# Will this change to a Trainium2 kernel pass its check?

The kernel runs 3 model parts in a row (retnet, t5enc, opt) on the 8 cores of one Trainium2 chip. It is written with Tile and Bass and kept as a source tree under src/, which a build step joins into one file. The check builds it, runs it in the instruction-level simulator with the race detector on, and compares the outputs with a reference. The source before the change passes.

## The change

~~~diff
--- a/src/retnet/layer.py
+++ b/src/retnet/layer.py
@@ -17,6 +17,7 @@
         env.stream.start()
         env.vectors.turn()
         self.angle_rows, self.angles, self.fade, self.res, self.turned = angle_rows, None, None, {}, {}
+        self.scaled = {}
         self.keys, self.values = [], []
     def place(self, c):
         return Place(c, c.index, c.index)
@@ -38,6 +39,7 @@
             start.append(tables.start_fade(env) if not start else None)
         extras = [lambda: residual_of(first), fade, lambda: residual_of(second), fade, lambda: env.consts.more(env)]
         yield from self.turn(second, BETWEEN, extras)
+        self.scaled_angles(second)
         for _ in env.vectors.groups[1:]:
             env.vectors.turn()
             yield BETWEEN
@@ -54,15 +56,20 @@
             if extras:
                 extras.pop(0)()
             yield wait
-        self.angles = self.angles or tables.angles(env, self.angle_rows)
-        cos, sin = tables.scaled_angles(env, self.angles[c], stats.along_rows(env, scale, c), c)
-        self.turned[c] = h, scale, cos, sin
+        self.turned[c] = h, scale
+    def scaled_angles(self, c):
+        if c not in self.scaled:
+            env = self.env
+            self.angles = self.angles or tables.angles(env, self.angle_rows)
+            along = stats.along_rows(env, self.turned[c][1], c)
+            self.scaled[c] = tables.scaled_angles(env, self.angles[c], along, c)
+        return self.scaled[c]
     def line(self, c, hand_over):
         env, place = self.env, self.place(c)
         yield lambda: len(self.keys) == c.index and c in self.turned
-        h, scale, cos, sin = self.turned[c]
+        h, scale = self.turned[c]
         env.before_send(56)
-        q, k, val, gate = yield from qkvg.run(env, h, scale, cos, sin, c)
+        q, k, val, gate = yield from qkvg.run(env, h, scale, lambda: self.scaled_angles(c), c)
         self.keys.append(k)
         self.values.append(val)
         env.before_send(12)
--- a/src/retnet/qkvg.py
+++ b/src/retnet/qkvg.py
@@ -3,7 +3,7 @@
 from src.common.linear import accumulate, tiles_by_token
 from src.common.weights import Rows
 from src.retnet import config
-def turned(env, name, area, h, cos, sin, chunk):
+def turned(env, name, area, h, angles, chunk):
     nc, n = env.nc, chunk.size
     yield from env.stream.wait([name])
     weight = env.stream.get(name)
@@ -13,6 +13,7 @@
         pairs = [(weight[:, k, first : config.DK : 2], h[:, k, :]) for k in range(KT)]
         accumulate(env, banks[-1][:, 0:n], pairs)
     even, odd = banks
+    cos, sin = angles()
     out = env.tile(f"{area}_{chunk.index}", [P, 2, n], BF)
     for i, (a, b, op) in enumerate(((even, odd, ALU.subtract), (odd, even, ALU.add))):
         left, right = env.tile("ret_turn", [P, n], F32), env.tile("ret_turn", [P, n], F32)
@@ -33,9 +34,9 @@
     yield from tiles_by_token(env, "lin", tokens, weight, config.DV, chunk.blocks, evacuate)
     env.stream.done(*weight.names)
     return out
-def run(env, h, scale, cos, sin, chunk):
-    q = yield from turned(env, "ret.q.0", "ret_q", h, cos, sin, chunk)
-    k = yield from turned(env, "ret.k.0", "ret_k", h, cos, sin, chunk)
+def run(env, h, scale, angles, chunk):
+    q = yield from turned(env, "ret.q.0", "ret_q", h, angles, chunk)
+    k = yield from turned(env, "ret.k.0", "ret_k", h, angles, chunk)
     val = yield from by_token(env, "ret.v", "ret_val", h, scale, ACT.Copy, chunk)
     gate = yield from by_token(env, "ret.g", "ret_gate", h, scale, ACT.Silu, chunk)
     return q, k, val, gate
~~~

## Review

The change moves the building of the scaled angles of the retention layer from turn to a later call. The first question is how src/retnet/layer.py orders turn, line and the yields around them.

~~~text
$ cat -n src/retnet/layer.py | sed -n '1,80p'
1	from src.common import output, project, residual, stats
2	from src.common.dims import J, P
3	from src.common.env import BF
4	from src.common.exchange import Place
5	from src.retnet import config, inputs, mlp, qkvg, retention, tables
6	BETWEEN = 4000
7	class Layer:
8	    def __init__(self, env):
9	        self.env = env
10	        first, second = config.CHUNKS
11	        env.vectors.load(env.nc.sync)
12	        self.rows = {first: inputs.load_blocks(env, first)}
13	        env.stream.start(2)
14	        angle_rows = tables.load_angles(env)
15	        env.stream.start(2)
16	        self.rows[second] = inputs.load_blocks(env, second)
17	        env.stream.start()
18	        env.vectors.turn()
19	        self.angle_rows, self.angles, self.fade, self.res, self.turned = angle_rows, None, None, {}, {}
20	        self.keys, self.values = [], []
21	    def place(self, c):
22	        return Place(c, c.index, c.index)
23	    def inputs(self):
24	        env = self.env
25	        env.before_send(0)
26	        first, second = config.CHUNKS
27	        yield from self.turn(first, 0, ())
28	        core = env.nc.gpsimd.partition_id()
29	        own = {c: inputs.load_own(env, c, core) for c in config.CHUNKS}
30	        for _ in env.vectors.groups[1:]:
31	            env.vectors.load(env.nc.gpsimd)
32	        yield 2 * BETWEEN
33	        def residual_of(c):
34	            self.res[c] = inputs.own_features(env, c, own[c])
35	        def fade(start=[]):
36	            if start:
37	                self.fade = tables.finish_fade(env, start[0])
38	            start.append(tables.start_fade(env) if not start else None)
39	        extras = [lambda: residual_of(first), fade, lambda: residual_of(second), fade, lambda: env.consts.more(env)]
40	        yield from self.turn(second, BETWEEN, extras)
41	        for _ in env.vectors.groups[1:]:
42	            env.vectors.turn()
43	            yield BETWEEN
44	    def turn(self, c, between, extras):
45	        env, extras = self.env, list(extras)
46	        h = env.exchange.feature_view(self.place(c))
47	        steps = inputs.turn(env, h, c, self.rows[c], between)
48	        while True:
49	            try:
50	                wait = next(steps)
51	            except StopIteration as end:
52	                scale = end.value
53	                break
54	            if extras:
55	                extras.pop(0)()
56	            yield wait
57	        self.angles = self.angles or tables.angles(env, self.angle_rows)
58	        cos, sin = tables.scaled_angles(env, self.angles[c], stats.along_rows(env, scale, c), c)
59	        self.turned[c] = h, scale, cos, sin
60	    def line(self, c, hand_over):
61	        env, place = self.env, self.place(c)
62	        yield lambda: len(self.keys) == c.index and c in self.turned
63	        h, scale, cos, sin = self.turned[c]
64	        env.before_send(56)
65	        q, k, val, gate = yield from qkvg.run(env, h, scale, cos, sin, c)
66	        self.keys.append(k)
67	        self.values.append(val)
68	        env.before_send(12)
69	        yield lambda: self.fade is not None and c in self.res
70	        mix = yield from retention.run(env, q, self.keys, self.values, gate, self.fade, c)
71	        res = self.res[c]
72	        arrivals = yield from project.partial(env, "ret.o", mix, 2, place, c)
73	        scale = yield from residual.add_and_send(env, place, arrivals, res, res, "ret.g_m", config.EPS, c)
74	        env.before_send(19)
75	        arrivals = yield from mlp.run(env, h, scale, place, c)
76	        out = env.tile(f"out_{c.index}", [P, J, c.size], BF)
77	        yield from residual.add(env, place, arrivals, res, out)
78	        hand_over(out)
79	        yield 20_000
80	        yield from output.deliver(env, out, c, 0, 20_000)
~~~

The change also passes a callable into turned in src/retnet/qkvg.py. The question is which PSUM banks and tiles are live there when the callable would run.

~~~text
$ cat -n src/retnet/qkvg.py | sed -n '1,60p'
1	from src.common.dims import KT, P
2	from src.common.env import ACT, ALU, BF, F32
3	from src.common.linear import accumulate, tiles_by_token
4	from src.common.weights import Rows
5	from src.retnet import config
6	def turned(env, name, area, h, cos, sin, chunk):
7	    nc, n = env.nc, chunk.size
8	    yield from env.stream.wait([name])
9	    weight = env.stream.get(name)
10	    banks = []
11	    for first in (0, 1):
12	        banks.append(env.bank("wide"))
13	        pairs = [(weight[:, k, first : config.DK : 2], h[:, k, :]) for k in range(KT)]
14	        accumulate(env, banks[-1][:, 0:n], pairs)
15	    even, odd = banks
16	    out = env.tile(f"{area}_{chunk.index}", [P, 2, n], BF)
17	    for i, (a, b, op) in enumerate(((even, odd, ALU.subtract), (odd, even, ALU.add))):
18	        left, right = env.tile("ret_turn", [P, n], F32), env.tile("ret_turn", [P, n], F32)
19	        nc.vector.tensor_tensor(left[:], a[:, 0:n], cos[:], ALU.mult)
20	        nc.vector.tensor_tensor(right[:], b[:, 0:n], sin[:], ALU.mult)
21	        nc.vector.tensor_tensor(out[:, i, :], left[:], right[:], op)
22	    env.stream.done(name)
23	    yield 0
24	    return out
25	def by_token(env, name, area, h, scale, func, chunk):
26	    weight = Rows(env.stream, name, KT, 8)
27	    out = env.tile(f"{area}_{chunk.index}", [P, len(chunk.blocks), config.DV], BF)
28	    def evacuate(i, block, bank):
29	        if func != ACT.Copy:
30	            env.other_table()
31	        env.nc.scalar.activation(out[:, i, :], bank, func, scale=scale[:, i : i + 1])
32	    tokens = lambda block: [h[:, k, block.here] for k in range(KT)]
33	    yield from tiles_by_token(env, "lin", tokens, weight, config.DV, chunk.blocks, evacuate)
34	    env.stream.done(*weight.names)
35	    return out
36	def run(env, h, scale, cos, sin, chunk):
37	    q = yield from turned(env, "ret.q.0", "ret_q", h, cos, sin, chunk)
38	    k = yield from turned(env, "ret.k.0", "ret_k", h, cos, sin, chunk)
39	    val = yield from by_token(env, "ret.v", "ret_val", h, scale, ACT.Copy, chunk)
40	    gate = yield from by_token(env, "ret.g", "ret_gate", h, scale, ACT.Silu, chunk)
41	    return q, k, val, gate
~~~

The helper functions that the change moves are scaled_angles, angles and along_rows. The question is in which files and lines they are defined and called.

~~~text
$ grep -rnE 'scaled_angles|def angles|along_rows|ret_turn|tables\.|angle_rows' src
src/retnet/layer.py:14:        angle_rows = tables.load_angles(env)
src/retnet/layer.py:19:        self.angle_rows, self.angles, self.fade, self.res, self.turned = angle_rows, None, None, {}, {}
src/retnet/layer.py:37:                self.fade = tables.finish_fade(env, start[0])
src/retnet/layer.py:38:            start.append(tables.start_fade(env) if not start else None)
src/retnet/layer.py:57:        self.angles = self.angles or tables.angles(env, self.angle_rows)
src/retnet/layer.py:58:        cos, sin = tables.scaled_angles(env, self.angles[c], stats.along_rows(env, scale, c), c)
src/retnet/tables.py:14:def angles(env, loaded):
src/retnet/tables.py:23:def scaled_angles(env, tables, along, chunk):
src/retnet/mlp.py:15:        bank, pre = env.bank("lin"), env.tile("ret_turn", [P, n], F32)
src/retnet/plan.py:24:    Shared([("ret_turn", 1536, 3)], [("x_junk", 4096, 1)], [("fade_gap", 3072, 1)]),
src/retnet/qkvg.py:18:        left, right = env.tile("ret_turn", [P, n], F32), env.tile("ret_turn", [P, n], F32)
src/common/stats.py:5:def along_rows(env, column, chunk):
~~~

Line 24 of src/retnet/plan.py shares one region among ret_turn, x_junk and fade_gap; angles runs at layer.py line 57. The question is which tiles tables.py allocates.

~~~text
$ cat -n src/retnet/tables.py | sed -n '1,80p'
1	from src.common.dims import P
2	from src.common.env import ACT, ALU, BF, F32
3	from src.common.evac import copy
4	from src.common.transpose import transpose_blocks
5	from src.retnet import config
6	from concourse import mybir
7	BLOCKS = config.TOKENS // P
8	def load_angles(env):
9	    out = []
10	    for name in ("retnet_cos", "retnet_sin"):
11	        out.append(env.tile("trig_rows", [P, BLOCKS, P], BF))
12	        env.nc.sync.dma_start(out=out[-1][:], in_=env.ins[name].rearrange("(b p) f -> p b f", p=P))
13	    return out
14	def angles(env, loaded):
15	    out = {c: [] for c in config.CHUNKS}
16	    for rows in loaded:
17	        for c in config.CHUNKS:
18	            turned = transpose_blocks(env, "wide", [rows[:, b.start // P, :] for b in c.blocks])
19	            tile = env.tile(f"ret_angles_{c.index}", [P, c.size], BF)
20	            copy(env, tile[:].rearrange("p (b q) -> p b q", q=P), turned)
21	            out[c].append(tile)
22	    return out
23	def scaled_angles(env, tables, along, chunk):
24	    out = []
25	    for name, table in zip(("ret_cos", "ret_sin"), tables):
26	        tile = env.tile(f"{name}_{chunk.index}", [P, chunk.size], F32)
27	        env.nc.vector.tensor_tensor(tile[:], table[:], along, ALU.mult)
28	        out.append(tile)
29	    return out
30	def start_fade(env):
31	    nc = env.nc
32	    decay = env.tile("ret_bn", [P, 1], BF)
33	    nc.gpsimd.dma_start(out=decay[:], in_=env.ins["retnet_log_decay"][0:1].partition_broadcast(P))
34	    decay32 = env.tile("ret_bn", [P, 1], F32)
35	    nc.vector.tensor_copy(decay32[:], decay[:])
36	    gap = env.tile("fade_gap", [P, config.TOKENS], mybir.dt.int32)
37	    nc.gpsimd.iota(gap[:], pattern=[[1, config.TOKENS]], base=0, channel_multiplier=-1)
38	    out = env.tile("ret_fade", [P, config.TOKENS], F32)
39	    nc.vector.tensor_scalar(out[:], gap[:], 0.0, None, ALU.max)
40	    env.exp_table()
41	    nc.scalar.activation(out[:], out[:], ACT.Exp, scale=decay32[:])
42	    return out
43	def finish_fade(env, out):
44	    nc = env.nc
45	    nc.vector.tensor_scalar(out[:], out[:], config.KEY_SCALE, None, ALU.mult)
46	    nc.gpsimd.affine_select(
47	        out[:], out[:], pattern=[[1, config.TOKENS]], compare_op=ALU.is_ge, fill=0.0, base=0, channel_multiplier=-1
48	    )
49	    return out
~~~

One shared region was seen in src/retnet/plan.py. The question is how the areas for the angles and the scaled angles are placed, and what shares them.

~~~text
$ cat -n src/retnet/plan.py | sed -n '1,80p'
1	from src.common.arena import Shared
2	from src.common.dims import KT
3	from src.common.weights import by_rows, rows
4	def _line(c, blocks):
5	    return [
6	        Shared(
7	            [(f"ret_angles_{c}", 768, 2), (f"ret_cos_{c}", 1536, 1), (f"ret_sin_{c}", 1536, 1)],
8	            [(f"ret_faded_{c}", blocks * 768, 1)],
9	            [(f"ret_mixT_{c}", 3072, 1)],
10	        ),
11	        (f"ret_q_{c}", 1536, 1),
12	        (f"ret_k_{c}", 1536, 1),
13	        (f"ret_val_{c}", 3072, 1),
14	        (f"ret_gate_{c}", 3072, 1),
15	        Shared([(f"ret_mix_{c}", 2048, 3)], [(f"ret_hid_{c}", 3072, 1)], [(f"ret_own_{c}", 1536, 1)]),
16	        (f"ret_cols_{c}", 32, 4),
17	    ]
18	AREAS = [
19	    *_line(0, 3),
20	    Shared(_line(1, 6), [("trig_rows", 1536, 2)]),
21	    ("ret_fade", 3072, 1),
22	    ("ret_gated", 1024, 2),
23	    ("ret_bn", 32, 4),
24	    Shared([("ret_turn", 1536, 3)], [("x_junk", 4096, 1)], [("fade_gap", 3072, 1)]),
25	]
26	EARLY = [("x_rows", 4096, 3)]
27	def loads(ins):
28	    w = {k.removeprefix("retnet_w_"): v for k, v in ins.items() if k.startswith("retnet_w_")}
29	    return (
30	        by_rows("ret.q", w["q"], KT)
31	        + by_rows("ret.k", w["k"], KT)
32	        + by_rows("ret.v", w["v"], 8)
33	        + by_rows("ret.g", w["g"], 8)
34	        + by_rows("ret.o", w["o"], 2)
35	        + by_rows("ret.up", w["up"], 8)
36	        + by_rows("ret.down", w["down"], 2)
37	    )
38	def vectors(ins):
39	    return [(["ret.g_a"], rows(ins["retnet_g_a"]))], [(["ret.g_m"], rows(ins["retnet_g_m"]))]
~~~

angles makes four transposes in all, each with the area wide, and trig_rows shares its region with the whole chunk 1 line. The question is how src/common/arena.py picks slots and places shared alternatives.

~~~text
$ cat -n src/common/arena.py | sed -n '1,80p'
1	from concourse import mybir
2	from src.common.dims import BANK, P
3	class Area:
4	    def __init__(self, pool, base, slot, count):
5	        self.pool, self.base, self.slot, self.count, self.turn = pool, base, slot, count, 0
6	    def tile(self, shape, dtype, name):
7	        size = mybir.dt.size(dtype)
8	        for n in shape[1:]:
9	            size *= n
10	        assert size <= self.slot, (name, size, self.slot)
11	        at = self.base + self.turn % self.count * self.slot
12	        self.turn += 1
13	        return self.pool.tile(list(shape), dtype, name=name, offset=at)
14	class Arena:
15	    def __init__(self, tc, ctx, sbuf, banks):
16	        self.pool = pool = ctx.enter_context(tc.sbuf_pool(name="arena", bufs=1))
17	        psum = ctx.enter_context(tc.psum_pool(name="banks", bufs=1))
18	        self.sbuf = {k: Area(pool, *v) for k, v in sbuf.items()}
19	        self.banks = {k: Area(psum, first * BANK, width * BANK, n) for k, (first, width, n) in banks.items()}
20	    def tile(self, area, shape, dtype, name=None):
21	        return self.sbuf[area].tile(shape, dtype, name or area)
22	    def bank(self, area, shape=(P, 512), dtype=mybir.dt.float32, name=None):
23	        return self.banks[area].tile(shape, dtype, name or area)
24	class Shared:
25	    def __init__(self, *lists):
26	        self.lists = lists
27	def stack(base, *rows):
28	    out = {}
29	    for row in rows:
30	        if isinstance(row, Shared):
31	            stacks = [stack(base, *rows) for rows in row.lists]
32	            for areas, _ in stacks:
33	                out |= areas
34	            base = max(end for _, end in stacks)
35	            continue
36	        name, slot, count = row
37	        assert slot % 32 == 0, name
38	        out[name] = (base, slot, count)
39	        base += slot * count
40	    return out, base
~~~

Area.tile in arena.py rotates by turn. The question is how many slots each of the bank areas wide, small and lin has.

~~~text
$ grep -rnE '"(wide|small|lin|ret_scores|ret_mix|diag)"|BANKS|AREAS' src
src/main.py:33:        env = Env(tc, ctx, ins, outs, layout.SBUF, layout.BANKS)
src/retnet/inputs.py:24:            turned = transpose_blocks(env, "wide", [rows[:, q * P : (q + 1) * P] for q in range(k, k + HALF)])
src/retnet/inputs.py:41:        turned = transpose_blocks(env, "wide", [rows[:, j * P : (j + 1) * P] for j in range(J)])
src/retnet/tables.py:18:            turned = transpose_blocks(env, "wide", [rows[:, b.start // P, :] for b in c.blocks])
src/retnet/mlp.py:15:        bank, pre = env.bank("lin"), env.tile("ret_turn", [P, n], F32)
src/retnet/plan.py:18:AREAS = [
src/retnet/retention.py:16:        bank = env.bank("ret_scores")
src/retnet/retention.py:32:        bank = env.bank("ret_mix")
src/retnet/retention.py:43:        turned = transpose_blocks(env, "wide", [gated[:, e * P : (e + 1) * P] for e in range(config.KV_TILES)])
src/retnet/qkvg.py:12:        banks.append(env.bank("wide"))
src/retnet/qkvg.py:33:    yield from tiles_by_token(env, "lin", tokens, weight, config.DV, chunk.blocks, evacuate)
src/common/stats.py:6:    c, bank = env.consts, env.bank("small")
src/common/stats.py:8:        diag = env.tile("diag", [P, P], F32)
src/common/stats.py:14:    bank, row = env.bank("small"), env.tile("stat_row", [1, 1, chunk.size], F32)
src/common/stats.py:19:    bank = env.bank("small")
src/common/stats.py:47:            bank = env.bank("small")
src/common/output.py:79:        turned = transpose_blocks(env, "wide", [mine[:, j, b.here] for j in range(J)])
src/common/project.py:22:            banks = [env.bank("wide") for _ in range(AT_ONCE)]
src/common/project.py:36:    bank = env.bank("wide")
src/common/vectors.py:17:        turned = env.bank("small", [P, 1024], BF)
src/common/env.py:46:            bank = self.bank("lin")
src/common/attention.py:16:    bank, last = env.bank("lin"), plan.sees(chunk.blocks[-1])
src/layout.py:37:    ("diag", 512, 1),
src/layout.py:55:_layers = [stack(_end, *areas) for areas in (retnet.AREAS, t5enc.AREAS, opt.AREAS)]
src/layout.py:61:BANKS = {
src/layout.py:62:    "lin": (0, 1, 2),
src/layout.py:63:    "wide": (2, 1, 4),
src/layout.py:64:    "ret_scores": (2, 1, 2),
src/layout.py:65:    "ret_mix": (4, 1, 2),
src/layout.py:70:    "small": (7, 1, 1),
src/opt/norm.py:49:        bank = self.env.bank("small")
src/opt/mlp.py:21:    yield from tiles_by_feature(env, "lin", weight, moving, range(config.HIDDEN_TILES), width, evacuate)
src/opt/plan.py:15:AREAS = [
src/opt/qkv.py:28:        yield from tiles_by_feature(env, "lin", weight, moving, range(heads.TILES), width, evacuate)
src/opt/qkv.py:33:        bank = env.bank("lin")[rows, 0 : config.QKV]
src/t5enc/mlp.py:18:        banks = [env.bank("lin") for _ in both]
src/t5enc/plan.py:6:AREAS = [*BEFORE_OPT, ("t5_hid_0", 3840, 1), ("t5_hid_1", 3840, 1), ("t5_pre", 1536, 3)]
src/t5enc/qkv.py:13:        env, "lin", Columns(env.stream, "t5.q", plan.QK_PIECES), moving, range(heads.TILES), n,
src/t5enc/qkv.py:22:        env, "lin", Columns(env.stream, "t5.k", plan.QK_PIECES), moving, range(heads.TILES), n,
src/t5enc/qkv.py:27:        env, "lin", lambda block: [h[:, i, block.here] for i in range(KT)],
~~~

layout.py line 63 gives wide 4 slots, so even, odd and four transposes make six. A hazard is that the fifth and sixth land on even and odd while unread. The function transpose_blocks is in src/common/transpose.py. The question is what fills its bank and what is returned.

~~~text
$ cat -n src/common/transpose.py | sed -n '1,30p'
1	from src.common.dims import P
2	from src.common.env import BF
3	def transpose_blocks(env, area, blocks):
4	    n, (p, f) = len(blocks), blocks[0].shape
5	    bank = env.bank(area, [P, 1024], BF)
6	    out = bank[0:f, 0 : n * p].rearrange("f (n p) -> f n p", p=p)
7	    for i, block in enumerate(blocks):
8	        env.transpose(out[:, i, :], block, env.consts.ident[0:p, 0:p])
9	    return out
~~~

Slot counts were seen, not the order of the instructions, so src/main.py, which hands layout.BANKS to Env at line 33, is read.

~~~text
$ cat -n src/main.py | sed -n '1,70p'
1	from contextlib import ExitStack
2	from src import layout, schedule
3	from src.common.consts import Consts
4	from src.common.dims import EVERY
5	from src.common.env import Env
6	from src.common.exchange import Exchange
7	from src.common.output import Results
8	from src.common.stream import WeightStream
9	from src.common.vectors import Vectors
10	def input_shard_spec():
11	    spec = {}
12	    for name in ("retnet_w_q", "retnet_w_k", "retnet_w_v", "retnet_w_g", "retnet_w_up"):
13	        spec[name] = (None, EVERY)
14	    for name in ("retnet_w_o", "retnet_w_down"):
15	        spec[name] = (EVERY, None)
16	    for name in ("retnet_g_m", "retnet_log_decay"):
17	        spec[name] = (EVERY,)
18	    for name in ("w_q", "w_k", "w_v", "w_gate", "w_up"):
19	        spec[f"t5enc_{name}"] = (None, EVERY)
20	    for name in ("w_o", "w_down", "pos_bias"):
21	        spec[f"t5enc_{name}"] = (EVERY, None)
22	    for name in ("g_a", "g_m"):
23	        spec[f"t5enc_{name}"] = (EVERY,)
24	    for name in ("w_q", "w_k", "w_v", "w_up"):
25	        spec[f"opt_{name}"] = (None, None, EVERY)
26	    for name in ("w_o", "w_down"):
27	        spec[f"opt_{name}"] = (None, EVERY, None)
28	    for name in ("g_a", "b_q", "b_k", "b_v", "b_o", "g_m", "b_up", "b_down"):
29	        spec[f"opt_{name}"] = (None, EVERY)
30	    return spec
31	def tile_stack_retnet_t5enc_opt_kernel(tc, ins, outs):
32	    with ExitStack() as ctx:
33	        env = Env(tc, ctx, ins, outs, layout.SBUF, layout.BANKS)
34	        ctx.enter_context(tc.manual_schedule())
35	        env.consts = Consts(env)
36	        env.consts.epsilons(env, layout.EPSILONS)
37	        env.stream = WeightStream(env, env.arena.pool, layout.LIMIT)
38	        layout.add_loads(env.stream, ins, lambda: env.t5_done)
39	        env.vectors = Vectors(env, layout.vectors(ins))
40	        env.exchange, env.results = Exchange(env, ctx), Results(env)
41	        schedule.run(env)
42	        env.exchange.finish()
~~~

main.py line 34 sets a manual schedule, so each engine likely keeps the program order. The question is where the library describes the offset argument and a tile laid over another that is live.

~~~text
$ grep -rnE 'offset=|explicit offset|overlapping tile|overlaps? (a|an|the|with)|manual_schedule' docs
(library or docs, not printed)
~~~

The search in docs pointed to docs/trainium-docs/programming-models/02-tile.md, lines 48 to 65. The question is what Tile does with a tile laid over a live one.

~~~text
$ cat -n docs/trainium-docs/programming-models/02-tile.md | sed -n '44,68p'
(library or docs, not printed)
~~~

Line 48 of the Tile page says that, with offset=, the first write to a tile is held until the last use of the tiles written before it on its bytes. Lines 184 and 194 of the Tile page were pointed to by the search in docs. The question is what the manual schedule fixes.

~~~text
$ cat -n docs/trainium-docs/programming-models/02-tile.md | sed -n '182,210p'
(library or docs, not printed)
~~~

Line 184 of the Tile page says that a manual schedule without engines= keeps the written order on every engine inside its region, and line 206 that the compile ends in a deadlock where a pool slot can be freed only by an instruction written later on the very engine that waits for the slot. The remaining question is whether the build stops on the PSUM cycle.

## Verdict

1. The change moves tables.angles and scaled_angles out of Layer.turn into a method that inputs calls for the second chunk and a callable that turned runs after both wide banks, even and odd, are filled and before the vector engine reads them.
2. Before, layer.py line 57 built the angles with neither bank live.
3. First use: after the first turn, inputs yields 2 * BETWEEN = 8000, and the second turn passes on the waits of its steps (layer.py lines 48 to 56), so retnet 0 likely enters turned first, as ret.q.0 is likely issued by start(2). Then self.angles is still None.
4. wide has 4 slots (layout.py line 63), used in rotation (arena.py line 11). With even in slot t and odd in t+1, the four transposes of tables.py lines 16 to 18 take t+2, t+3, t and t+1. No yield lies between.
5. The third transpose (sin, chunk 0) must wait for the last use of even. That use is qkvg.py line 20 at i = 1, even times sin, and sin needs the third transpose. The fourth likewise waits for odd. The waits form a cycle; under manual_schedule (main.py line 34) the order is fixed too, so the build most likely stops.
6. trig_rows shares bytes with ret_angles_1 (0 to 1536) and ret_cos_1 (1536 to 3072), and also with ret_faded_1 and ret_mixT_1, which start at byte 0 as well. Each cos transpose precedes the copy over its rows, so this is closed for ret_angles_1.
7. Open but lighter: users of the one small bank outside the lines read. The cycle weighs most: deadlock.

Forecast: deadlock.

## The check

~~~text
tile_stack_retnet_t5enc_opt.py: 49 modules, 1957 lines
E   concourse.bass_interp.DeadlockException: Deadlock detected!
E   Tile ret_o_1_733 (needed by I-19341, InstRemoteWaitInc from src/common/stream.py:97) is waiting for a slot of tag 'offset=151008 bytes=8192 bufs=1 align_bytes=32' of pool 'arena' (bufs=1); all of that tag's slots are held by ret_q_0_139.
E   Tile wide_343 (needed by I-344, InstMatmult from src/common/env.py:51) is waiting for a slot of tag 'offset=8192 bytes=2048 bufs=1 align_bytes=32' of pool 'banks' (bufs=1); all of that tag's slots are held by wide_297.
E   If the tiles on a line above must be live at the same time, raise bufs= for their tag or give some of them another tag.
E   If tiles on the same bytes must be live at the same time, give one of them other bytes, for example with offset= or a larger ring window.
Core 0 deadlocked waiting for tile slot ret_o_1_733 (space=SB, bytes=1048576, tag=Some("offset=151008 bytes=8192 bufs=1 align_bytes=32_arena_95")) in I-19341
Core 0 deadlocked waiting for tile slot wide_343 (space=PSUM, bytes=262144, tag=Some("offset=8192 bytes=2048 bufs=1 align_bytes=32_banks_98")) in I-344
(cores stuck: [0]; every core's waits and its program are in check.log)
1 failed
~~~

## Finding the cause

The build stopped as forecast: wide_343, needed by the transpose I-344 from env.py line 51, waits for bank bytes 8192 held by wide_297. vectors.py line 17 also takes the small bank. The question is whether that bank stays live over a yield, when the moved along_rows could run.

~~~text
$ cat -n src/common/vectors.py | sed -n '1,45p'
1	from src.common.dims import P
2	from src.common.env import BF, F32
3	class Vectors:
4	    def __init__(self, env, groups):
5	        self.env, self.at, self.tiles, self.bf16, self.rows, self.groups = env, {}, [], [], [], groups
6	    def load(self, queue):
7	        raw, n, g = self.env.tile("vector_rows", [P, P], BF), 0, len(self.rows)
8	        for names, view in self.groups[g]:
9	            count = view.shape[0] // len(names)
10	            queue.dma_start(out=raw[n : n + view.shape[0], :], in_=view)
11	            for name in names:
12	                self.at[name] = g, n
13	                n += count
14	        self.rows.append((raw, n))
15	    def turn(self):
16	        env, (raw, n) = self.env, self.rows[len(self.tiles)]
17	        turned = env.bank("small", [P, 1024], BF)
18	        env.transpose(turned[:, 0:n], raw[0:n, :], env.consts.ident[0:n, 0:n])
19	        g = len(self.tiles)
20	        self.tiles.append(env.tile(f"vectors_{g}", [P, n], F32))
21	        env.nc.vector.tensor_copy(self.tiles[g][:], turned[:, 0:n])
22	        self.bf16.append(env.tile(f"exact_{g}", [P, n], BF))
23	        env.nc.vector.tensor_copy(self.bf16[g][:], turned[:, 0:n])
24	    def column(self, name, i=0):
25	        return self.columns(name, i, 1)
26	    def exact(self, name, i=0):
27	        return self.exact_columns(name, 1, i)
28	    def exact_columns(self, name, n, i=0):
29	        group, at = self.at[name]
30	        return self.bf16[group][:, at + i : at + i + n]
31	    def columns(self, name, i, n):
32	        group, at = self.at[name]
33	        return self.tiles[group][:, at + i : at + i + n]
~~~

The message names wide_297 as holder and wide_343 as waiter. The question is which instructions check.log lists for these two tiles.

~~~text
$ grep -rnE 'wide_(297|298|3[0-4][0-9])|I-344\b' check.log
2:Core 0, ins I-345, InstMatmult from src/common/env.py:51 deadlocked waiting for instruction I-344, InstMatmult from src/common/env.py:51 to start in instruction I-345
3:Core 0, ins I-346, InstMatmult from src/common/env.py:51 deadlocked waiting for instruction I-344, InstMatmult from src/common/env.py:51 to start in instruction I-346
5:Core 0, ins I-348, InstTensorCopy from src/common/evac.py:6 deadlocked waiting for instruction I-344, InstMatmult from src/common/env.py:51 to complete in instruction I-348
104:Core 0, ins I-429, InstMatmult from src/common/env.py:51 deadlocked waiting for instruction I-344, InstMatmult from src/common/env.py:51 to start in instruction I-429
105:Core 0, ins I-430, InstMatmult from src/common/env.py:51 deadlocked waiting for instruction I-344, InstMatmult from src/common/env.py:51 to start in instruction I-430
107:Core 0, ins I-431, InstMatmult from src/common/env.py:51 deadlocked waiting for instruction I-344, InstMatmult from src/common/env.py:51 to start in instruction I-431
110:Core 0, ins I-432, InstMatmult from src/common/env.py:51 deadlocked waiting for instruction I-344, InstMatmult from src/common/env.py:51 to start in instruction I-432
114:Core 0, ins I-433, InstMatmult from src/common/env.py:51 deadlocked waiting for instruction I-344, InstMatmult from src/common/env.py:51 to start in instruction I-433
119:Core 0, ins I-434, InstMatmult from src/common/env.py:51 deadlocked waiting for instruction I-344, InstMatmult from src/common/env.py:51 to start in instruction I-434
129:Core 0, ins I-435, InstMatmult from src/common/env.py:51 deadlocked waiting for instruction I-344, InstMatmult from src/common/env.py:51 to start in instruction I-435
132:Core 0, ins I-436, InstMatmult from src/common/env.py:51 deadlocked waiting for instruction I-344, InstMatmult from src/common/env.py:51 to start in instruction I-436
148:Core 0, ins I-437, InstTensorTensor from src/retnet/inputs.py:26 deadlocked waiting for instruction I-344, InstMatmult from src/common/env.py:51 to start in instruction I-437
46858:Core 0, ins I-19304, BassTilePoolBoundary (release boundary of pool banks) from src/main.py:32 deadlocked waiting for instruction I-344, InstMatmult from src/common/env.py:51 to complete in instruction I-19304
59020:Core 0, ins I-19305, BassTilePoolBoundary (release boundary of pool arena) from src/main.py:32 deadlocked waiting for instruction I-344, InstMatmult from src/common/env.py:51 to complete in instruction I-19305
66711:Core 0, ins I-21696, BassTileRelease from test_sim_stack_retnet_t5enc_opt.py::865 deadlocked waiting for instruction I-344, InstMatmult from src/common/env.py:51 to complete in instruction I-21696
73817:Core 0, ins I-21718, BassTileRelease from test_sim_stack_retnet_t5enc_opt.py::865 deadlocked waiting for instruction I-344, InstMatmult from src/common/env.py:51 to complete in instruction I-21718
[cut]
~~~

The lines of vectors.py show no yield between the transpose at line 18 and the copies at lines 21 and 23, so the small bank is not held over one. check.log shows I-344 as the transpose of trig_rows_151 into wide_343. The question is whether transposing the angle tables in the lin banks, numbers 0 and 1, removes the cycle.

The build names wide_343, needed by I-344 (env.py line 51, a transpose of trig_rows_151), waiting for PSUM offset 8192, bank 4, held by wide_297. The first call of angles() now comes inside turned of src/retnet/qkvg.py, after even and odd were filled in two wide banks and before the vector engine read them. tables.angles then takes four more wide banks, while layout.py gives wide four in rotation, so the third and fourth transposes fall on even and odd. The third yields sin of chunk 0, and the last read of even multiplies it by that sin, so each waits for the other. The line of the change that set this off is cos, sin = angles() after even, odd = banks.

~~~diff
--- a/src/retnet/tables.py
+++ b/src/retnet/tables.py
@@ -15,7 +15,7 @@
     out = {c: [] for c in config.CHUNKS}
     for rows in loaded:
         for c in config.CHUNKS:
-            turned = transpose_blocks(env, "wide", [rows[:, b.start // P, :] for b in c.blocks])
+            turned = transpose_blocks(env, "lin", [rows[:, b.start // P, :] for b in c.blocks])
             tile = env.tile(f"ret_angles_{c.index}", [P, c.size], BF)
             copy(env, tile[:].rearrange("p (b q) -> p b q", q=P), turned)
             out[c].append(tile)
~~~

The build should complete and the check should pass. The four transposes rotate over banks 0 and 1, each freed by a copy written before the next use of its bank, while even and odd stay in the wide banks 2 to 5 until their vector reads. The angles stay deferred as the change intended.

~~~text
tile_stack_retnet_t5enc_opt.py: 49 modules, 1957 lines
Relative error of output 0 in the simulator: 4.507e-03
Relative error of output 1 in the simulator: 6.092e-03
Relative error of output 2 in the simulator: 7.601e-03
1 passed
~~~

## Why

In the changed src/retnet/qkvg.py, turned fills even and odd in two wide banks, then calls angles(). If the tables are not yet built, tables.angles takes four more wide banks, while src/layout.py gives wide four in rotation, so the third and fourth fall on even and odd. The third bank must wait for the last read of even, which multiplies it by the sine of chunk 0, and that sine comes from the third bank. The build stopped with wide_343 waiting for a slot held by wide_297; that these are the third bank and even is inferred. With these transposes in lin and the deferral kept, the check passed.

The build failed where four wide banks were taken between the filling of even and odd and their reads; it held where the tables were built before that filling, as in the source before the change, or in lin.

Read before the verdict: src/retnet/layer.py:1-80, src/retnet/qkvg.py:1-60, src/retnet/tables.py:1-80, src/retnet/plan.py:1-80, src/common/arena.py:1-80, src/common/transpose.py:1-30, src/main.py:1-70, docs/trainium-docs/programming-models/02-tile.md:44-68, docs/trainium-docs/programming-models/02-tile.md:182-210.
